# Will this change to a Trainium2 kernel pass its check?

The kernel runs 3 model parts in a row (lintf, moonenc, read2) on the 8 cores of one Trainium2 chip. It is written with Tile and Bass and kept as a source tree under src/, which a build step joins into one file. The check builds it, runs it in the instruction-level simulator with the race detector on, and compares the outputs with a reference. The source before the change passes.

## The change

~~~diff
--- a/src/lintf/merge.py
+++ b/src/lintf/merge.py
@@ -14,9 +14,10 @@
         mm.chain(pe, banks.bank(K.pairs, n)[:96, :], [(K.c.ident1[:], L.xo[:, 512 * n : 512 * n + 512])], stop=False)
 def columns(K):
     pe, act, c = K.pe, K.act, K.c
+    pe.wait_ge(K.vec, 2)
     for n in ("l.b_mup", "m.g_a0", "m.g_m0", "m.g_a1", "m.g_m1"):
         pe.wait_ge(K.ring[N[n] % RING], 16 * (N[n] // RING + 1))
-    up, gains = banks.half(K.pairs, 2)[:, :8], banks.half(K.pairs, 3)[: MC.KP, :16]
+    up, gains = banks.half(K.pairs, 6)[:, :8], banks.half(K.pairs, 7)[: MC.KP, :16]
     vectors.turn(pe, c, up, C.VEC_UP, 1, 512, 4)
     vectors.turn(pe, c, gains, MC.VEC, 4, MC.D, MC.KB).then_inc(K.vec, 1)
     act.wait_ge(K.vec, 3)
--- a/src/lintf/mix.py
+++ b/src/lintf/mix.py
@@ -1,17 +1,18 @@
 from src.common import banks, exchange, mm
 from src.common.names import AF, OP, P
 from src.lintf.project import DONE, V
-PE = {"scores": (1, 5), "k": (3, 7), "states": (4, 9), "out": (8, 10), "turned": (11, 12)}
+PE = {"k": (1, 6), "scores": (2, 7), "states": (4, 9), "out": (5, 10), "turned": (11, 12)}
 AC = {"k": (1, 4), "states": (3, 6), "turned": (7, 8)}
 TURNED_K = (range(3), range(3, 5))
 SLOTS = (range(3), range(3, 5))
-SCORES, OUT, TURNED = ((4, 6), (4, 5)), (2, 6), (3, 7)
+KTURN, SCORES, OUT, TURNED = (2, 0), ((3, 0), (4, 5)), (2, 6), (3, 7)
 def turned_k(K, g):
     pe, act, L, M = K.pe, K.act, K.l, K.lm
     tiles = TURNED_K[g]
-    out = banks.half(K.pairs, 0)
-    pe.wait_ge(M.dv1, DONE[g]["k"])
-    pe.wait_ge(*((M.ac2, AC["k"][0]) if g else (M.ac1, 18)))
+    out = banks.half(K.pairs, KTURN[g])
+    pe.wait_ge(M.dv1, DONE[1]["k"] if g else 27)
+    if g:
+        pe.wait_ge(M.dv2, 2)
     mm.turn(pe, K.c.ident, [(out[:, n * P : (n + 1) * P], L.kT[:, c * P : (c + 1) * P]) for n, c in enumerate(tiles)]).then_inc(M.pe2, 1)
     act.wait_ge(M.pe2, PE["k"][g])
     dst = L.ktok[:, tiles[0] : tiles[-1] + 1, :].rearrange("p c e -> p (c e)")
@@ -19,7 +20,8 @@
 def scores(K, g):
     pe, L, M = K.pe, K.l, K.lm
     pe.wait_ge(M.dv1, DONE[g]["q"])
-    pe.wait_ge(*((M.dv2, 2) if g else (M.ac1, V[0])))
+    if g == 0:
+        pe.wait_ge(M.ac1, 16)
     for i in range(3):
         tok = slice((3 * g + i) * P, (3 * g + i + 1) * P)
         for h in range(2):
@@ -40,8 +42,7 @@
     act.wait_ge(K.made, 11)
     pe.wait_ge(M.ac2, AC["k"][g])
     pe.wait_ge(M.ac1, V[g])
-    if g:
-        pe.wait_ge(M.ac2, AC["states"][0])
+    pe.wait_ge(*((M.ac2, AC["states"][0]) if g else (M.ac1, 18)))
     acc = banks.bank(K.pairs, 1)
     for s in slots:
         out = acc[:, (s - slots[0]) * 130 : (s - slots[0] + 1) * 130]
@@ -56,8 +57,6 @@
     pe, L, M = K.pe, K.l, K.lm
     pe.wait_ge(M.dv2, 2 * g + 2)
     pe.wait_ge(M.ac1, V[g])
-    if g == 0:
-        pe.wait_ge(K.vec, 5)
     for i in range(3 * g, 3 * g + 3):
         tok = slice(i * P, (i + 1) * P)
         out = banks.bank(K.pairs, OUT[g])[:, (i % 3) * 130 : (i % 3 + 1) * 130]
--- a/src/lintf/program.py
+++ b/src/lintf/program.py
@@ -16,46 +16,46 @@
     norm1.rows(K)
     norm1.turns(K, 0)
     norm1.columns(K)
-    spin(7, 3)
     norm1.turns(K, 1)
-    spin(7, 1)
+    merge.columns(K)
     norm1.turns(K, 2)
-    spin(7, 2)
+    spin(4, 2)
     norm1.out(K, 0, K.act, range(8))
     project.sums(K, 0, "kqv")
     project.elu_act(K, 0)
     project.elu_dve(K, 0, "k")
     for i in range(3, 6):
         norm1.turns(K, i)
-    spin(7, 2)
+    spin(7, 3)
     norm1.out(K, 1, K.dve, range(4, 8))
     norm1.out(K, 1, K.act, range(4))
     project.v_out(K, 0)
     project.elu_dve(K, 0, "q")
-    project.sums(K, 1, "kq")
-    mix.scores(K, 0)
+    def between():
+        mix.turned_k(K, 0)
+        mix.scores(K, 0)
+    project.sums(K, 1, "kq", between)
     for h in range(2):
         mix.masked(K, 0, h)
-    mix.turned_k(K, 0)
+    mix.states(K, 0)
     project.elu_act(K, 1)
     project.sums(K, 1, "v")
-    mix.states(K, 0)
     project.v_out(K, 1)
-    project.elu_dve(K, 1, "k")
-    project.elu_dve(K, 1, "q")
-    merge.columns(K)
+    mix.outputs(K, 0)
+    for s in "kq":
+        project.elu_dve(K, 1, s)
+    mix.turned_k(K, 1)
     mix.scores(K, 1)
     for h in range(2):
         mix.masked(K, 1, h)
-    mix.turned_k(K, 1)
-    mix.outputs(K, 0)
     mix.states(K, 1)
     mix.divided(K, 0)
-    spin(3, 1)
+    spin(2, 1)
     mix.outputs(K, 1)
     mix.divided(K, 1)
     mix.turned(K, 0)
     merge.residual(K)
+    spin(5, 2)
     mix.turned(K, 1)
     mix.send(K)
 def run(K):
--- a/src/lintf/project.py
+++ b/src/lintf/project.py
@@ -16,12 +16,12 @@
     ones = K.c.ones[row, :].unsqueeze(1).to_broadcast([1, 3, P])
     acc = {s: banks.bank(K.pairs, BANKS[g][s])[:, : C.HALF] for s in names}
     if g == 0:
-        pe.wait_ge(K.vec, 2)
+        pe.wait_ge(K.vec, 5)
         for s in names:
             for n in ("b_" + s, "w" + s):
                 pe.wait_ge(K.ring[N["l." + n] % RING], 16 * (N["l." + n] // RING + 1))
     else:
-        pe.wait_ge(M.dv2 if "v" in names else M.dv1, 2 if "v" in names else DONE[0]["k"])
+        pe.wait_ge(M.ac1 if "v" in names else M.dv1, V[0] if "v" in names else DONE[0]["k"])
     for s in names:
         bias = K.c.rows[row, BIAS[s] : BIAS[s] + P]
         out = acc[s].rearrange("p (i t) -> p i t", i=3)
--- a/src/order.py
+++ b/src/order.py
@@ -1,7 +1,10 @@
+EARLY = ("l.g_a", "l.b_a", "l.g_m", "l.b_m", "l.b_mup", "m.g_a0", "m.g_m0", "m.g_a1", "m.g_m1")
+FIRST = (
+    "l.x0", "l.x1", "l.x2", "l.x3", "l.b_k", "l.b_q", "l.b_v", "l.wk", "l.wq", "l.x4", "l.wv", "l.x5",
+    "l.b_o", "l.wo0", "l.wo1", "l.wu0", "l.wu1", "l.wd", "l.b_mdown", "m.b_dn",
+)
 OWN = ("l.xo", "m.cos", "m.sin")
 REST = (
-    "l.x0", "l.x1", "l.x2", "l.g_a", "l.b_a", "l.g_m", "l.b_m", "l.b_k", "l.b_q", "l.b_v", "l.wk", "l.wq", "l.x3", "l.wv", "l.x4", "l.x5",
-    "l.b_mup", "m.g_a0", "m.g_m0", "m.g_a1", "m.g_m1", "l.b_o", "l.b_mdown", "m.b_dn", "l.wo0", "l.wo1", "l.wu0", "l.wu1", "l.wd",
     ("lm", "land_mix", 16), ("lm", "out_mix", 16), "m.up0", "m.b_up0",
     ("lm", "land_h3", 16), ("lm", "out_h", 64), "r.tab0", "m.wq0", "m.wk0", "m.wv0",
     ("lm", "land_p3", 16), ("lm", "out_p", 64), "m.wo0", "r.tab1",
@@ -10,6 +13,5 @@
     ("mm", "land_qkv1", 16), ("mm", "out_qkv1", 32), "m.dn1", "r.g_m", "r.g_out", "r.tab3",
     ("mm", "land_mix1", 16), ("mm", "out_mix1", 16), "r.tab4", "r.gate", "r.up", "r.tab5", "r.wd",
 )
-_NAMES = [x for x in REST if isinstance(x, str)]
-N = {name: n for n, name in enumerate(_NAMES[:16] + list(OWN) + _NAMES[16:])}
+N = {name: n for n, name in enumerate(EARLY + FIRST + OWN + tuple(x for x in REST if isinstance(x, str)))}
 
--- a/src/schedule.py
+++ b/src/schedule.py
@@ -28,11 +28,12 @@
     K.ins = {n: {k[len(n) + 1 :]: v for k, v in ins.items() if k.startswith(n + "_")} for n in ("lintf", "moonenc", "read2")}
     return K
 def weights(K):
-    pid = K.act.partition_id()
-    own = lintf_loads.own(K.l, K.ins["lintf"], pid) | moonenc_loads.own(K.c, K.ins["moonenc"], pid)
-    stream.run(K.act, K, order.OWN, order.N, own)
     loads = lintf_loads.loads(K.l, K.c, K.ins["lintf"]) | moonenc_loads.loads(K.m, K.c, K.ins["moonenc"]) | read2_loads.loads(K.r, K.ins["read2"])
-    stream.run(K.sp, K, order.REST, order.N, loads)
+    stream.run(K.act, K, order.EARLY, order.N, loads)
+    stream.run(K.sp, K, order.FIRST, order.N, loads)
+    pid = K.sp.partition_id()
+    loads |= lintf_loads.own(K.l, K.ins["lintf"], pid) | moonenc_loads.own(K.c, K.ins["moonenc"], pid)
+    stream.run(K.sp, K, order.OWN + order.REST, order.N, loads)
 def spread_results(K, y0, y1):
     K.pool.wait_ge(K.rm.land_h2, 16)
     exchange.gather(K.pool, y0[:, :, :], K.l.y[:], K.rm.land_y0, K.rm.sent, "R p f -> S R p f")
~~~

## Review

No result has been printed yet. The first question is what lines 1 to 80 of src/lintf/mix.py hold before the change: which semaphores the functions there wait on and increment, and which banks they use.

~~~text
$ cat -n src/lintf/mix.py | sed -n '1,80p'
1	from src.common import banks, exchange, mm
2	from src.common.names import AF, OP, P
3	from src.lintf.project import DONE, V
4	PE = {"scores": (1, 5), "k": (3, 7), "states": (4, 9), "out": (8, 10), "turned": (11, 12)}
5	AC = {"k": (1, 4), "states": (3, 6), "turned": (7, 8)}
6	TURNED_K = (range(3), range(3, 5))
7	SLOTS = (range(3), range(3, 5))
8	SCORES, OUT, TURNED = ((4, 6), (4, 5)), (2, 6), (3, 7)
9	def turned_k(K, g):
10	    pe, act, L, M = K.pe, K.act, K.l, K.lm
11	    tiles = TURNED_K[g]
12	    out = banks.half(K.pairs, 0)
13	    pe.wait_ge(M.dv1, DONE[g]["k"])
14	    pe.wait_ge(*((M.ac2, AC["k"][0]) if g else (M.ac1, 18)))
15	    mm.turn(pe, K.c.ident, [(out[:, n * P : (n + 1) * P], L.kT[:, c * P : (c + 1) * P]) for n, c in enumerate(tiles)]).then_inc(M.pe2, 1)
16	    act.wait_ge(M.pe2, PE["k"][g])
17	    dst = L.ktok[:, tiles[0] : tiles[-1] + 1, :].rearrange("p c e -> p (c e)")
18	    act.activation(dst, out[:, : len(tiles) * P], AF.Copy).then_inc(M.ac2, 1)
19	def scores(K, g):
20	    pe, L, M = K.pe, K.l, K.lm
21	    pe.wait_ge(M.dv1, DONE[g]["q"])
22	    pe.wait_ge(*((M.dv2, 2) if g else (M.ac1, V[0])))
23	    for i in range(3):
24	        tok = slice((3 * g + i) * P, (3 * g + i + 1) * P)
25	        for h in range(2):
26	            rows = slice(64 * h, 64 * h + 64)
27	            out = banks.bank(K.pairs, SCORES[g][h])[:, i * P : (i + 1) * P]
28	            m = pe.matmul(out, L.kT[rows, tok], L.qT[rows, tok], start=True, stop=True, skip_group_check=True)
29	            if i == 2:
30	                m.then_inc(M.pe2, 1)
31	def masked(K, g, h):
32	    dve, L, M = K.dve, K.l, K.lm
33	    dve.wait_ge(M.pe2, PE["scores"][g] + h)
34	    src = banks.bank(K.pairs, SCORES[g][h])[:, : 3 * P].rearrange("p (i t) -> p i t", t=P)
35	    mask = K.c.mask[:].unsqueeze(1).to_broadcast([P, 3, P])
36	    dve.tensor_tensor(L.A[:, h, 3 * g : 3 * g + 3, :], src, mask, OP.mult).then_inc(M.dv2, 1)
37	def states(K, g):
38	    pe, act, L, M = K.pe, K.act, K.l, K.lm
39	    slots = SLOTS[g]
40	    act.wait_ge(K.made, 11)
41	    pe.wait_ge(M.ac2, AC["k"][g])
42	    pe.wait_ge(M.ac1, V[g])
43	    if g:
44	        pe.wait_ge(M.ac2, AC["states"][0])
45	    acc = banks.bank(K.pairs, 1)
46	    for s in slots:
47	        out = acc[:, (s - slots[0]) * 130 : (s - slots[0] + 1) * 130]
48	        last = mm.chain(pe, out, [(L.ktok[:, c, :], L.va[:, c].rearrange("p h e -> p (h e)")) for c in range(s + 1)])
49	    last.then_inc(M.pe2, 1)
50	    act.wait_ge(M.pe2, PE["states"][g])
51	    src = acc[:, : len(slots) * 130].rearrange("p (s e) -> p s e", e=130)
52	    for h in range(2):
53	        rows, cols = slice(64 * h, 64 * h + 64), slice(65 * h, 65 * h + 65)
54	        act.activation(L.state[rows, slots[0] : slots[-1] + 1, cols], src[rows, :, cols], AF.Copy).then_inc(M.ac2, 1)
55	def outputs(K, g):
56	    pe, L, M = K.pe, K.l, K.lm
57	    pe.wait_ge(M.dv2, 2 * g + 2)
58	    pe.wait_ge(M.ac1, V[g])
59	    if g == 0:
60	        pe.wait_ge(K.vec, 5)
61	    for i in range(3 * g, 3 * g + 3):
62	        tok = slice(i * P, (i + 1) * P)
63	        out = banks.bank(K.pairs, OUT[g])[:, (i % 3) * 130 : (i % 3 + 1) * 130]
64	        for h in range(2):
65	            last = mm.chain(pe, out[:, 65 * h : 65 * h + 65], [(L.A[:, h, i, :], L.va[:, i, h, :])], start=h == 0, stop=i == 0)
66	        if i in (1, 4):
67	            pe.wait_ge(M.ac2, AC["states"][g])
68	        if i:
69	            last = mm.chain(pe, out, [(L.qT[:, tok], L.state[:, i - 1, :])], start=False)
70	    last.then_inc(M.pe2, 1)
71	def divided(K, g):
72	    dve, L, M = K.dve, K.l, K.lm
73	    dve.wait_ge(M.pe2, PE["out"][g])
74	    tiles = slice(3 * g, 3 * g + 3)
75	    out = banks.bank(K.pairs, OUT[g])[:, :390].rearrange("p (i h e) -> p i h e", i=3, h=2)
76	    den = L.den[:, tiles, :]
77	    dve.tensor_scalar(den, out[:, :, :, 64], 1e-6, None, OP.add).then_inc(M.dv2, 1)
78	    dve.wait_ge(M.dv2, 3 * g + 5)
79	    dve.reciprocal(den, den).then_inc(M.dv2, 1)
80	    dve.wait_ge(M.dv2, 3 * g + 6)
~~~

That file gives mix.turned_k bank 0 at lines 12 to 15, scores in banks 4 to 6 at line 8, and states in bank 1 at line 45. The next question is what src/lintf/project.py holds: its BANKS table, DONE, V and its increments of dv1 and ac1.

~~~text
$ cat -n src/lintf/project.py | sed -n '1,80p'
1	from src.common import banks
2	from src.common.names import AF, OP, P
3	from src.common.stream import RING
4	from src.lintf import config as C
5	from src.order import N
6	BANKS = ({"q": 4, "k": 5, "v": 6}, {"q": 7, "k": 5, "v": 6})
7	SUMS = ({"k": 4, "q": 5, "v": 6}, {"k": 10, "q": 11, "v": 12})
8	RELU = ({"k": 11, "q": 12}, {"k": 20, "q": 21})
9	DONE = ({"k": 25, "q": 30}, {"k": 31, "q": 32})
10	V = (19, 24)
11	BIAS = {"q": 0, "k": P, "v": 2 * P}
12	ORDER = (range(8), (4, 0, 5, 1, 6, 2, 7, 3))
13	def sums(K, g, names, meanwhile=None):
14	    pe, L, M = K.pe, K.l, K.lm
15	    row = slice(C.ROW_QK, C.ROW_QK + 1)
16	    ones = K.c.ones[row, :].unsqueeze(1).to_broadcast([1, 3, P])
17	    acc = {s: banks.bank(K.pairs, BANKS[g][s])[:, : C.HALF] for s in names}
18	    if g == 0:
19	        pe.wait_ge(K.vec, 2)
20	        for s in names:
21	            for n in ("b_" + s, "w" + s):
22	                pe.wait_ge(K.ring[N["l." + n] % RING], 16 * (N["l." + n] // RING + 1))
23	    else:
24	        pe.wait_ge(M.dv2 if "v" in names else M.dv1, 2 if "v" in names else DONE[0]["k"])
25	    for s in names:
26	        bias = K.c.rows[row, BIAS[s] : BIAS[s] + P]
27	        out = acc[s].rearrange("p (i t) -> p i t", i=3)
28	        left, right = (K.c.ones[row, :], bias.unsqueeze(1).to_broadcast([1, 3, P])) if s == "v" else (bias, ones)
29	        pe.matmul(out, left, right, start=True, stop=False, skip_group_check=True)
30	    for n, j in enumerate(ORDER[g]):
31	        if n == 4 and meanwhile:
32	            meanwhile()
33	        if g == 0:
34	            pe.wait_ge(M.ac1, 3 + j)
35	        elif "k" in names:
36	            pe.wait_ge(M.ac1 if j < 4 else M.dv1, 15 + j if j < 4 else 22 + j)
37	        stop = n == 7
38	        for s in names:
39	            w = {"q": L.wq, "k": L.wk, "v": L.wv}[s][:, j, :]
40	            if s != "v":
41	                last = pe.matmul(acc[s], w, L.hT[:, j, g * C.HALF : (g + 1) * C.HALF], start=False, stop=stop, skip_group_check=True)
42	            else:
43	                for i in range(3):
44	                    tokens = L.hT[:, j, g * C.HALF + i * P : g * C.HALF + (i + 1) * P]
45	                    last = pe.matmul(acc[s][:, i * P : (i + 1) * P], tokens, w, start=False, stop=stop, skip_group_check=True)
46	            if stop:
47	                last.then_inc(M.pe1, 1)
48	def elu_act(K, g):
49	    act, L, M = K.act, K.l, K.lm
50	    for s in "kq":
51	        act.wait_ge(M.pe1, SUMS[g][s])
52	        if g == 1:
53	            act.wait_ge(M.dv1, DONE[0][s])
54	        src = banks.bank(K.pairs, BANKS[g][s])[:, : C.HALF]
55	        act.activation(L.e[:, "qk".index(s), :], src, AF.Relu, scale=-1.0).then_inc(M.ac1, 1)
56	    for s in "kq":
57	        e = L.e[:, "qk".index(s), :]
58	        act.wait_ge(M.ac1, RELU[g][s])
59	        act.activation(e, e, AF.Exp, scale=-1.0).then_inc(M.ac1, 1)
60	def elu_dve(K, g, s):
61	    dve, L, M = K.dve, K.l, K.lm
62	    out = (L.qT if s == "q" else L.kT)[:, g * C.HALF : (g + 1) * C.HALF]
63	    src = banks.bank(K.pairs, BANKS[g][s])[:, : C.HALF]
64	    dve.wait_ge(M.ac1, RELU[g][s] + 2)
65	    dve.scalar_tensor_tensor(out, src, 1.0, L.e[:, "qk".index(s), :], OP.add, OP.max).then_inc(M.dv1, 1)
66	def v_out(K, g):
67	    act, L, M = K.act, K.l, K.lm
68	    act.wait_ge(M.pe1, SUMS[g]["v"])
69	    act.wait_ge(K.made, 11)
70	    src = banks.bank(K.pairs, BANKS[g]["v"])[:, : C.HALF].rearrange("p (i h e) -> p i h e", i=3, h=2)
71	    act.activation(L.va[:, 3 * g : 3 * g + 3, :, 0:64], src, AF.Copy).then_inc(M.ac1, 1)
~~~

The first listing of mix.py left its later part, after line 80, unread. What do these last lines hold for divided, turned and send: their waits, increments and banks?

~~~text
$ cat -n src/lintf/mix.py | sed -n '80,130p'
80	    dve.wait_ge(M.dv2, 3 * g + 6)
81	    mix = L.mix[:, tiles, :].rearrange("p i (h e) -> p i h e", h=2)
82	    dve.tensor_tensor(mix, out[:, :, :, 0:64], den.unsqueeze(3).to_broadcast([P, 3, 2, 64]), OP.mult).then_inc(M.dv2, 1)
83	def turned(K, g):
84	    pe, act, L, M = K.pe, K.act, K.l, K.lm
85	    pe.wait_ge(M.dv2, 3 * g + 7)
86	    out = banks.half(K.pairs, TURNED[g])
87	    mm.turn(pe, K.c.ident, [(out[:, n * P : (n + 1) * P], L.mix[:, 3 * g + n, :]) for n in range(3)]).then_inc(M.pe2, 1)
88	    act.wait_ge(M.pe2, PE["turned"][g])
89	    dst = L.mixT[:, :, 3 * g : 3 * g + 3, :].rearrange("p s i r -> p i s r")
90	    act.activation(dst, out[:, : 3 * P].rearrange("p (i s r) -> p i s r", i=3, r=16), AF.Copy).then_inc(M.ac2, 1)
91	def send(K):
92	    pool, L, M = K.pool, K.l, K.lm
93	    pool.wait_ge(M.ready, 16)
94	    pool.wait_ge(M.ac2, AC["turned"][1])
95	    exchange.scatter(pool, L.mixA[:], L.mixT[:].rearrange("p s i r -> p s (i r)"), M.land_mix, M.out_mix, "R p S f -> S p R f")
~~~

The calling order in src/lintf/program.py decides the engine order. What do the first 80 lines of that file hold before the change, including spin and the start of run?

~~~text
$ cat -n src/lintf/program.py | sed -n '1,80p'
1	from src.common import banks, exchange, warm
2	from src.common.names import AF
3	from src.lintf import merge, mix, mlp, norm1, project
4	from src.moonenc import program as moonenc
5	from src.moonenc.project import tables
6	from src.read2 import fill
7	from src.read2.config import WINDOWS
8	def start(K):
9	    K.c.make(K.pool, K.made)
10	    K.pool.memset(K.l.va[:], 1.0).then_inc(K.made, 1)
11	    K.pool.memset(K.l.state[:], 0.0).then_inc(K.made, 1)
12	    exchange.credit(K.pool, K.lm.ready, K.lm.out_ready)
13	    K.c.picker(K.nc, K.made)
14	    K.pe.wait_ge(K.made, 3)
15	def heads(K, spin):
16	    norm1.rows(K)
17	    norm1.turns(K, 0)
18	    norm1.columns(K)
19	    spin(7, 3)
20	    norm1.turns(K, 1)
21	    spin(7, 1)
22	    norm1.turns(K, 2)
23	    spin(7, 2)
24	    norm1.out(K, 0, K.act, range(8))
25	    project.sums(K, 0, "kqv")
26	    project.elu_act(K, 0)
27	    project.elu_dve(K, 0, "k")
28	    for i in range(3, 6):
29	        norm1.turns(K, i)
30	    spin(7, 2)
31	    norm1.out(K, 1, K.dve, range(4, 8))
32	    norm1.out(K, 1, K.act, range(4))
33	    project.v_out(K, 0)
34	    project.elu_dve(K, 0, "q")
35	    project.sums(K, 1, "kq")
36	    mix.scores(K, 0)
37	    for h in range(2):
38	        mix.masked(K, 0, h)
39	    mix.turned_k(K, 0)
40	    project.elu_act(K, 1)
41	    project.sums(K, 1, "v")
42	    mix.states(K, 0)
43	    project.v_out(K, 1)
44	    project.elu_dve(K, 1, "k")
45	    project.elu_dve(K, 1, "q")
46	    merge.columns(K)
47	    mix.scores(K, 1)
48	    for h in range(2):
49	        mix.masked(K, 1, h)
50	    mix.turned_k(K, 1)
51	    mix.outputs(K, 0)
52	    mix.states(K, 1)
53	    mix.divided(K, 0)
54	    spin(3, 1)
55	    mix.outputs(K, 1)
56	    mix.divided(K, 1)
57	    mix.turned(K, 0)
58	    merge.residual(K)
59	    mix.turned(K, 1)
60	    mix.send(K)
61	def run(K):
62	    def spin(bank, count):
63	        warm.spin(K.pe, K.c.ident, banks.bank(K.pairs, bank), count)
64	    start(K)
65	    spin(4, 15)
66	    heads(K, spin)
67	    spin(5, 12)
68	    merge.sums(K)
69	    spin(5, 10)
70	    merge.normed(K)
71	    merge.turned(K)
72	    merge.spread(K)
73	    tables(K)
74	    moonenc.prepare(K)
75	    K.act.preload_act_table(AF.Gelu_apprx_tanh)
76	    spin(4, 15)
77	    mlp.up(K, 0)
78	    mlp.up(K, 1)
79	    for i in (0, 1):
80	        mlp.down(K, i)
~~~

The change moves merge.columns and its banks. What do the lines of src/lintf/merge.py hold: banks, waits and increments of K.vec?

~~~text
$ cat -n src/lintf/merge.py | sed -n '1,70p'
1	from src.common import banks, exchange, mm, norm, vectors
2	from src.common.names import AF, OP
3	from src.common.stream import RING
4	from src.lintf import config as C
5	from src.lintf import mix
6	from src.moonenc import config as MC
7	from src.order import N
8	def residual(K):
9	    pe, L = K.pe, K.l
10	    pe.wait_ge(K.lm.ac2, mix.AC["states"][1])
11	    for n in ("xo", "b_o"):
12	        pe.wait_ge(K.ring[N["l." + n] % RING], 16 * (N["l." + n] // RING + 1))
13	    for n in range(2):
14	        mm.chain(pe, banks.bank(K.pairs, n)[:96, :], [(K.c.ident1[:], L.xo[:, 512 * n : 512 * n + 512])], stop=False)
15	def columns(K):
16	    pe, act, c = K.pe, K.act, K.c
17	    for n in ("l.b_mup", "m.g_a0", "m.g_m0", "m.g_a1", "m.g_m1"):
18	        pe.wait_ge(K.ring[N[n] % RING], 16 * (N[n] // RING + 1))
19	    up, gains = banks.half(K.pairs, 2)[:, :8], banks.half(K.pairs, 3)[: MC.KP, :16]
20	    vectors.turn(pe, c, up, C.VEC_UP, 1, 512, 4)
21	    vectors.turn(pe, c, gains, MC.VEC, 4, MC.D, MC.KB).then_inc(K.vec, 1)
22	    act.wait_ge(K.vec, 3)
23	    vectors.out(act, c.cols[:, C.B_UP : C.B_UP + 4], up, 1, 4).then_inc(K.vec, 1)
24	    vectors.out(act, c.cols[: MC.KP, MC.GAIN : MC.GAIN + 16], gains, 4, MC.KB).then_inc(K.vec, 1)
25	def sums(K):
26	    pe, L, M = K.pe, K.l, K.lm
27	    pe.wait_ge(M.land_mix, 16)
28	    for n in ("wo0", "wo1"):
29	        pe.wait_ge(K.ring[N["l." + n] % RING], 16 * (N["l." + n] // RING + 1))
30	    for n in range(2):
31	        at = slice(512 * n, 512 * n + 512)
32	        mm.chain(pe, banks.bank(K.pairs, n)[:96, :], [(L.mixA[:, r, :], L.wo[:, r, at]) for r in range(8)], start=False).then_inc(M.pe3, 1)
33	def normed(K):
34	    dve, act, pool, L, M = K.dve, K.act, K.pool, K.l, K.lm
35	    half = [banks.bank(K.pairs, n)[:96, :] for n in range(2)]
36	    st, mv, rstd, nmr = L.st[:96, 0], L.mv[:96, 0], L.rstd[:96, 0:1], L.nmr[:96, 0:1]
37	    for n in range(2):
38	        dve.wait_ge(M.pe3, 1 + n)
39	        last = norm.moments(dve, st[:, n : n + 1], half[n], 512)
40	    last.then_inc(M.dv3, 1)
41	    dve.wait_ge(M.dv3, 1)
42	    dve.bn_aggr(mv, st).then_inc(M.dv3, 1)
43	    dve.wait_ge(M.dv3, 2)
44	    dve.tensor_scalar(mv[:, 1:2], mv[:, 1:2], C.EPS, None, OP.add).then_inc(M.dv3, 1)
45	    pool.wait_ge(M.dv3, 3)
46	    norm.inverse(pool, rstd, mv[:, 1:2], K.c.half[:96]).then_inc(M.po3, 1)
47	    dve.wait_ge(M.po3, 1)
48	    norm.minus(dve, nmr, mv[:, 0:1], rstd).then_inc(M.dv3, 1)
49	    norm.center(dve, L.xh2[:, :512], half[0], mv[:, 0:1], rstd).then_inc(M.dv3, 1)
50	    act.wait_ge(M.dv3, 4)
51	    norm.center_act(act, L.xh2[:, 512:], half[1], nmr, rstd).then_inc(M.ac3, 1)
52	def turned(K):
53	    pe, act, dve, L, M, c = K.pe, K.act, K.dve, K.l, K.lm, K.c.cols
54	    pe.wait_ge(M.dv3, 5)
55	    pe.wait_ge(M.ac3, 1)
56	    x = L.xh2[:].rearrange("p (c j) -> p j c", j=8)
57	    for n, blocks in enumerate((range(5), range(5, 8))):
58	        out = banks.half(K.pairs, 2 + n)
59	        mm.turn(pe, K.c.ident, [(out[:, (j % 5) * 96 : (j % 5 + 1) * 96], x[:, j, :]) for j in blocks]).then_inc(M.pe3, 1)
60	    dve.wait_ge(M.pe3, 3)
61	    act.wait_ge(M.pe3, 4)
62	    for j in range(8):
63	        src = banks.half(K.pairs, 2 + j // 5)[:, (j % 5) * 96 : (j % 5 + 1) * 96].rearrange("p (i r) -> p i r", r=16)
64	        gain, bias = c[:, C.G_M[j] : C.G_M[j] + 1], c[:, C.B_M[j] : C.B_M[j] + 1]
65	        if j < 5:
66	            dve.tensor_scalar(L.h2[:, :, j, :], src, gain, bias, OP.mult, OP.add).then_inc(M.dv3, 1)
67	        else:
68	            act.activation(L.h2[:, :, j, :], src, AF.Identity, scale=gain, bias=bias).then_inc(M.ac3, 1)
69	    act.wait_ge(M.dv3, 5)
70	    for n in range(2):
~~~

The listings so far gave the calling order, the wait of merge.columns on K.vec and the elu counts. The next question is what src/lintf/norm1.py does in rows, turns, columns and out: which banks it fills and which engines increment ac1, dv1 and pe1.

~~~text
$ cat -n src/lintf/norm1.py | sed -n '1,80p'
1	from src.common import banks, mm, norm, vectors
2	from src.common.names import AF, OP
3	from src.common.stream import RING
4	from src.lintf import config as C
5	from src.order import N
6	def columns(K):
7	    pe, act, c = K.pe, K.act, K.c
8	    for n in ("g_a", "b_a", "g_m", "b_m"):
9	        pe.wait_ge(K.ring[N["l." + n] % RING], 16 * (N["l." + n] // RING + 1))
10	    psum = banks.half(K.pairs, 5)
11	    vectors.turn(pe, c, psum, C.VEC, 4, C.D, 8).then_inc(K.vec, 1)
12	    act.wait_ge(K.vec, 1)
13	    vectors.out(act, c.cols[:, :32], psum, 4, 8).then_inc(K.vec, 1)
14	def stats(K, i):
15	    dve, L, M, n = K.dve, K.l, K.lm, N[f"l.x{i}"]
16	    dve.wait_ge(K.ring[n % RING], 16 * (n // RING + 1))
17	    norm.moments(dve, L.st[:, i % 2], L.x[:, i, :], C.D).then_inc(M.dv1, 1)
18	def rows(K):
19	    dve, pool, act, L, M = K.dve, K.pool, K.act, K.l, K.lm
20	    stats(K, 0)
21	    for i in range(C.TILES):
22	        mv, mean, var, rstd = L.mv[:, i], L.mv[:, i, 0:1], L.mv[:, i, 1:2], L.rstd[:, i : i + 1]
23	        dve.wait_ge(M.dv1, max(4 * i, 1))
24	        dve.bn_aggr(mv, L.st[:, i % 2]).then_inc(M.dv1, 1)
25	        dve.wait_ge(M.dv1, 4 * i + 2)
26	        dve.tensor_scalar(var, var, C.EPS, None, OP.add).then_inc(M.dv1, 1)
27	        pool.wait_ge(M.dv1, 4 * i + 3)
28	        norm.inverse(pool, rstd, var, K.c.half[:]).then_inc(M.po1, 1)
29	        if i < 5:
30	            stats(K, i + 1)
31	        dve.wait_ge(M.po1, i + 1)
32	        if i < 2:
33	            norm.minus(dve, L.nmr[:, i : i + 1], mean, rstd).then_inc(M.dv1, 1)
34	            act.wait_ge(M.dv1, 4 * i + 5)
35	            norm.center_act(act, L.xh[:, i, :], L.x[:, i, :], L.nmr[:, i : i + 1], rstd).then_inc(M.ac1, 1)
36	        else:
37	            if i > 2:
38	                dve.wait_ge(M.pe1, i - 2)
39	            norm.center(dve, L.xh[:, i % 3, :], L.x[:, i, :], mean, rstd).then_inc(M.dv1, 1)
40	def turns(K, i):
41	    pe, L, M = K.pe, K.l, K.lm
42	    pe.wait_ge(M.ac1 if i < 2 else M.dv1, i + 1 if i < 2 else min(4 * i + 5, 24))
43	    x = L.xh[:, i % 3, :].rearrange("p (c j) -> p j c", j=8)
44	    for b in range(4):
45	        if i == 3:
46	            pe.wait_ge(M.ac1, 2 * b + 4)
47	        out = banks.half(K.pairs, b)[:, :768].rearrange("p (j i c) -> p j i c", j=2, i=3)
48	        last = mm.turn(pe, K.c.ident, [(out[:, j, i % 3, :], x[:, 2 * b + j, :]) for j in range(2)])
49	    last.then_inc(M.pe1, 1)
50	def out(K, g, engine, blocks):
51	    c, L, M = K.c.cols, K.l, K.lm
52	    engine.wait_ge(K.vec, 2)
53	    engine.wait_ge(M.pe1, 3 if g == 0 else 9)
54	    for j in blocks:
55	        src = banks.half(K.pairs, j // 2)[:, (j % 2) * C.HALF : (j % 2 + 1) * C.HALF]
56	        dst, gain, bias = L.hT[:, j, g * C.HALF : (g + 1) * C.HALF], c[:, C.G_A[j] : C.G_A[j] + 1], c[:, C.B_A[j] : C.B_A[j] + 1]
57	        if engine is K.act:
58	            engine.activation(dst, src, AF.Identity, scale=gain, bias=bias).then_inc(M.ac1, 1)
59	        else:
60	            engine.tensor_scalar(dst, src, gain, bias, OP.mult, OP.add).then_inc(M.dv1, 1)
~~~

The load order is renumbered by the change to src/order.py. What does src/common/stream.py do with RING, with the order and with the semaphores of the ring?

~~~text
$ cat -n src/common/stream.py | sed -n '1,60p'
1	RING = 16
2	def ring(tc):
3	    return [tc.alloc_semaphore(f"load{k}") for k in range(RING)]
4	def run(queue, K, names, numbers, loads):
5	    for name in names:
6	        if not isinstance(name, str):
7	            marks, semaphore, count = name
8	            queue.wait_ge(getattr(getattr(K, marks), semaphore), count)
9	            continue
10	        n = numbers[name]
11	        if n >= RING:
12	            queue.wait_ge(K.ring[n % RING], 16 * (n // RING))
13	        queue.dma_start(*loads[name]).then_inc(K.ring[n % RING], 16)
~~~

The bank numbers in mix.py and merge.py are resolved by src/common/banks.py, which is not read yet. How do bank and half map a number to a pair and to bytes of PSUM?

~~~text
$ cat -n src/common/banks.py | sed -n '1,40p'
1	from src.common.names import BF, F32, P
2	def place(nc):
3	    return [nc.alloc_psum_tensor(f"pair{k}", [P, 2, 512], F32) for k in range(4)]
4	def bank(pairs, k):
5	    return pairs[k // 2][:, k % 2, :]
6	def half(pairs, k):
7	    return pairs[k // 2][:, k % 2, :].bitcast(BF)
~~~

The numbers passed to stream.run decide the ring semaphore of each load. What does src/order.py hold before the change, with the names, the semaphore entries and the numbering?

~~~text
$ cat -n src/order.py | sed -n '1,20p'
1	OWN = ("l.xo", "m.cos", "m.sin")
2	REST = (
3	    "l.x0", "l.x1", "l.x2", "l.g_a", "l.b_a", "l.g_m", "l.b_m", "l.b_k", "l.b_q", "l.b_v", "l.wk", "l.wq", "l.x3", "l.wv", "l.x4", "l.x5",
4	    "l.b_mup", "m.g_a0", "m.g_m0", "m.g_a1", "m.g_m1", "l.b_o", "l.b_mdown", "m.b_dn", "l.wo0", "l.wo1", "l.wu0", "l.wu1", "l.wd",
5	    ("lm", "land_mix", 16), ("lm", "out_mix", 16), "m.up0", "m.b_up0",
6	    ("lm", "land_h3", 16), ("lm", "out_h", 64), "r.tab0", "m.wq0", "m.wk0", "m.wv0",
7	    ("lm", "land_p3", 16), ("lm", "out_p", 64), "m.wo0", "r.tab1",
8	    ("mm", "land_qkv0", 16), ("mm", "out_qkv0", 32), "m.dn0", "m.wq1", "m.wk1", "m.wv1",
9	    ("mm", "land_mix0", 16), ("mm", "out_mix0", 16), "r.tab2", ("mm", "peC", 3), "m.wo1", ("mm", "peC", 8), "m.up1", "m.b_up1",
10	    ("mm", "land_qkv1", 16), ("mm", "out_qkv1", 32), "m.dn1", "r.g_m", "r.g_out", "r.tab3",
11	    ("mm", "land_mix1", 16), ("mm", "out_mix1", 16), "r.tab4", "r.gate", "r.up", "r.tab5", "r.wd",
12	)
13	_NAMES = [x for x in REST if isinstance(x, str)]
14	N = {name: n for n, name in enumerate(_NAMES[:16] + list(OWN) + _NAMES[16:])}
~~~

The lines of src/lintf/project.py and mix.py, with the counts read, close the bank swaps. The hazards are spin(2,1) against mix.divided(0) reading bank 2, the ring renumbering and the K.vec counts. What does warm.spin write, and how many columns?

~~~text
$ cat -n src/common/warm.py | sed -n '1,30p'
1	from src.common.names import P
2	def spin(pe, ident, bank, count):
3	    out = bank.rearrange("p (n c) -> p n c", c=P)
4	    rhs = ident[:].unsqueeze(1).to_broadcast([P, 4, P])
5	    for _ in range(count):
6	        pe.matmul(out, ident[:], rhs, start=True, stop=True)
~~~

warm.spin lines 3 to 6 write four blocks of P columns, so the whole bank, with no wait; nothing read so far orders spin(2,1) behind mix.divided(0). Whether a missing order on PSUM is reported and under which name is not shown yet. Which documentation lines speak of a race in PSUM?

~~~text
$ grep -rnE '[Rr]ace.*PSUM|PSUM.*[Rr]ace|[Rr]ace detector' docs
(library or docs, not printed)
~~~

The grep in docs, at 02-psum.md line 206, says unordered accesses of two engines to one bank and quadrant are reported. Does the check report the unordered accesses to bank 2?

## Verdict

1. The change moves heads' work, swaps banks, renumbers loads, and turns spin(3, 1) after mix.divided(0) in src/lintf/program.py into spin(2, 1).
2. Fires: mix.outputs(0) fills bank 2 (OUT, mix.py lines 8 and 63). DVE reads it in divided(0), lines 75 to 82, raising dv2 to 5, 6, 7. spin(2, 1) writes the whole bank with start=True (warm.py lines 3 to 6). Between them PE waits for dv1 31 and 32, dv2 2, ac1 24 and ac2 4 and 3; none reaches dv2 7. Before, the spin used bank 3, which divided(0) does not read. PE likely overwrites first; the detector is likely to report it.
3. Closed: bank 2 for turned_k(0) has dv1 27, and outputs(0) follows states(0), which waits ac2 1. Banks 3 and 0 for scores(0) have dv1 30 and ac1 16. Bank 0 for turned_k(1) has dv2 2; banks 4 and 5 for scores(1) have dv1 32; bank 6 for the v sums has ac1 19.
4. Closed: pe2 runs 1 to 12 and ac2 1 to 8 in the new order. PE waits for K.vec 2 before its increment to 3 in merge.columns, and sums(0) waits for 5.
5. Closed: the loads ahead of the first semaphore entry in REST number 9 + 20 + 3 = 32, as before (16 + 3 + 13); stream.py line 12 chains each ring semaphore.

Forecast: data race.

## The check

~~~text
tile_stack_lintf_moonenc_read2.py: 41 modules, 1766 lines
E   concourse.bass_interp.WorkerRaceCondition: Worker process crashed during simulation: 1 (exit code 1), 2 (exit code 1), 3 (exit code 1), 4 (exit code 1), 5 (exit code 1), 6 (exit code 1), 7 (exit code 1), 8 (exit code 1)
E   Worker 1 raised bass_rust.PsumBankConflict: PSUM bank conflict (core 0): DVE READ(pair1) and the earlier PE WRITE(pair1) both use PSUM bank 2, partitions 0-31, and nothing orders them: the earlier instruction is PE instruction #211 and engine DVE is only synchronized with PE instructions through #201. Two engines may not access one 2048-byte PSUM bank within the same 32-partition quadrant at the same time, reads included and whether or not their bytes overlap (here partitions 0-127 on PE and 0-127 on DVE): the bank is one single-ported RAM per partition and the hardware does not arbitrate. On trn2 the NEFF runs to completion and NRT reports TRAINIUM_NC_ERROR_TYPE_PSUM_COLLISION (NRT_EXEC_COMPLETED_WITH_ERR, code 1004), a colliding read can return corrupted data and a colliding Activation or DVE write is mostly dropped; measured for every pairing of a PE write, an Activation read or write and a DVE read or write in one block, clean across quadrants and across banks. Order the two with a semaphore wait, or put them on different banks. (neuron-cc's scheduler fences such pairs, in a 
E   Prior Instruction I-777 :  PE Matmult out=[dt.float32@pair1_set:[[1024, 128], [1, 512]]] in=[dt.bfloat16@timed_kernel/c_ident_94_set:[[128, 128], [0, 4], [1, 128]], dt.bfloat16@timed_kernel/c_ident_94_set:[[128, 128], [1, 128]]] start_tensor_calc=True stop_tensor_calc=True tile_size=(128, 128) tile_position=(0, 0)  layer=timed_kernel
E   Current Instruction I-772 : DVE TensorScalarPtr wait:S[l_pe2]>=5 out=[dt.float32@timed_kernel/l_den_137_set:[[12, 128], [1, 6]]] in=[dt.float32@pair1_set+64:[[1024, 128], [65, 6]], 0.000001] op0=AluOpType.add reverse0=False op1=AluOpType.bypass reverse1=False apply_transpose=False is_tensor_scalar_addr=False is_scalar_tensor_tensor=False is_tensor_tensor_scan=False negate_second_output=False  update:S[l_dv2]++1 layer=timed_kernel
E   Prior WRITE AP: PhysicalAccessPattern(ap=[[1024, 128], [1, 512]], offset=0, dtype=dt.float32, dynamic_ap_info=None, memref='pair1', memsetref='pair1_set', shape_register=None, bass_ap=None)
E   Current READ AP: PhysicalAccessPattern(ap=[[1024, 128], [65, 6]], offset=64, dtype=dt.float32, dynamic_ap_info=None, memref='pair1', memsetref='pair1_set', shape_register=None, bass_ap=None)
E   Prior Instruction Traceback:
E     File "test_sim_stack_lintf_moonenc_read2.py", line 1161, in test_tile_stack_lintf_moonenc_read2
E       _rtest()
E     File "test_sim_stack_lintf_moonenc_read2.py", line 867, in test_tile_stack_lintf_moonenc_read2
E       _ret = tile_stack_lintf_moonenc_read2_kernel(tc, ins, outs)
E     File "src/main.py:12, in tile_stack_lintf_moonenc_read2_kernel
E       schedule__run(tc, ins, outs)
E     File "src/schedule.py:63, in schedule__run
E       lintf_program__run(K)
E     File "src/lintf/program.py:66, in lintf_program__run
E       lintf_program__heads(K, spin)
E     File "src/lintf/program.py:53, in lintf_program__heads
E       spin(2, 1)
E     File "src/lintf/program.py:63, in spin
E       common_warm__spin(K.pe, K.c.ident, common_banks__bank(K.pairs, bank), count)
E     File "src/common/warm.py:6, in common_warm__spin
E       pe.matmul(out, ident[:], rhs, start=True, stop=True)
E   Current Instruction Traceback:
E     File "test_sim_stack_lintf_moonenc_read2.py", line 1161, in test_tile_stack_lintf_moonenc_read2
E       _rtest()
E     File "test_sim_stack_lintf_moonenc_read2.py", line 867, in test_tile_stack_lintf_moonenc_read2
E       _ret = tile_stack_lintf_moonenc_read2_kernel(tc, ins, outs)
E     File "src/main.py:12, in tile_stack_lintf_moonenc_read2_kernel
E       schedule__run(tc, ins, outs)
E     File "src/schedule.py:63, in schedule__run
E       lintf_program__run(K)
E     File "src/lintf/program.py:66, in lintf_program__run
E       lintf_program__heads(K, spin)
E     File "src/lintf/program.py:52, in lintf_program__heads
E       lintf_mix__divided(K, 0)
E     File "src/lintf/mix.py:76, in lintf_mix__divided
E       dve.tensor_scalar(den, out[:, :, :, 64], 1e-6, None, common_names__OP.add).then_inc(M.dv2, 1)
E   (The other workers' errors are in this exception's `raised`, and on stderr.)
1 failed
~~~

## Finding the cause

The result confirmed it: the check reports the unordered accesses to bank 2, by the spin at program.py line 53 and divided(0) at mix.py line 76. The lines read for bank 3 show masked(0, 0) as its last reader before the spin, covered by PE's wait for dv2 2 in turned_k(1); mix.turned(0) fills the bank only after the spin. Does the kernel pass with the spin in bank 3?

The message names PsumBankConflict on bank 2: PE Matmult I-777 from spin(2, 1), src/lintf/program.py line 53, and the DVE read I-772 from mix.divided(0), src/lintf/mix.py line 76. DVE waits there for pe2 5, raised by outputs(0), and has learned nothing of the later spin. PE waits, between outputs(0) and the spin, for dv1 31, dv2 2, dv1 32, ac2 4, ac1 24, ac2 3, but not for dv2 7, which divided(0) raises last. The spin thus wrote bank 2, still holding the outputs that divided(0) had to read. The line of the change that set it off is spin(3, 1) turned into spin(2, 1). Bank 3 held scores(0), read before dv2 1, and PE waits for dv2 2 in turned_k(1).

~~~diff
--- a/src/lintf/program.py
+++ b/src/lintf/program.py
@@ -50,7 +50,7 @@
         mix.masked(K, 1, h)
     mix.states(K, 1)
     mix.divided(K, 0)
-    spin(2, 1)
+    spin(3, 1)
     mix.outputs(K, 1)
     mix.divided(K, 1)
     mix.turned(K, 0)
~~~

The kernel should pass. The spin now writes bank 3, whose scores DVE has read by dv2 1 before PE goes past dv2 2, and mix.turned(0) fills bank 3 later on the same engine. One risk stays: a later defect hidden by the early crash, likely a small one.

~~~text
tile_stack_lintf_moonenc_read2.py: 41 modules, 1766 lines
Relative error of output 0 in the simulator: 3.095e-03
Relative error of output 1 in the simulator: 3.554e-03
Relative error of output 2 in the simulator: 9.596e-03
1 passed
~~~

## Why

The change turned spin(3, 1) into spin(2, 1) in src/lintf/program.py. On PE this spin follows mix.outputs(0), which fills PSUM bank 2, and warm.spin writes that whole bank. On DVE, mix.divided(0) reads bank 2 once pe2 reaches 5, and its last read raises dv2 to 7. Between outputs(0) and the spin, PE waits for no dv2 count above 2, and no other wait there rests on divided(0), so nothing ordered the two. The check raised PsumBankConflict, naming the spin's Matmult at program.py line 53 and the DVE read at mix.py line 76. With that one line set back, the rest of the change passed.

In these versions, the spin between outputs(0) and outputs(1) failed in bank 2, where PE had not waited for divided(0), and held in bank 3, whose latest reader PE had already waited for.

Read before the verdict: src/lintf/mix.py:1-80, src/lintf/project.py:1-80, src/lintf/mix.py:80-130, src/lintf/program.py:1-80, src/lintf/merge.py:1-70, src/lintf/norm1.py:1-80, src/common/stream.py:1-60, src/common/banks.py:1-40, src/order.py:1-20, src/common/warm.py:1-30.
